# Will this change to a Trainium2 kernel pass its check?

The kernel runs 3 model parts in a row (starcoder3, gmlpb, pe) on the 8 cores of one Trainium2 chip. It is written with Tile and Bass and kept as a source tree under src/, which a build step joins into one file. The check builds it, runs it in the instruction-level simulator with the race detector on, and compares the outputs with a reference. The source before the change passes.

## The change

~~~diff
--- a/src/common/rope.py
+++ b/src/common/rope.py
@@ -1,33 +1,34 @@
 from src.common.banks import half
 from src.common.kit import ALU
-def table(s, raw, loaded, tiles, width, twice, wide, ring, out):
-    dve, pe = s.dve, s.pe
-    i, w = wide.take(dve)
+def tables(s, raws, loaded, tiles, width, twice, wides, ring, outs):
+    dve, pe, act, marks = s.dve, s.pe, s.act, []
     dve.wait(loaded)
-    if twice:
-        parts = [w[:, :, h * width : (h + 1) * width] for h in range(2)]
-    else:
-        v = w.rearrange("p t (h c two) -> p t h c two", h=2, two=2)
-        parts = [v[:, :, h, :, e] for h in range(2) for e in range(2)]
-    for part in parts:
-        mark = dve.mark(dve.e.tensor_copy(part, raw))
-    b, ps = ring.take(pe)
-    pe.wait(mark, s.m["ident"])
-    for t in range(tiles):
-        last = pe.e.transpose(half(ps)[:, t * 128 : (t + 1) * 128], w[:, t], s.c["ident"])
-    done = pe.mark(last)
-    wide.give(i, done)
-    dve.wait(done)
-    mark = dve.mark(dve.e.tensor_copy(out.rearrange("f (p t) -> f t p", t=tiles), half(ps)[:, : tiles * 128].rearrange("f (t p) -> f t p", t=tiles)))
-    ring.give(b, mark)
-    return mark
+    for raw, w in zip(raws, wides):
+        if twice:
+            parts = [w[:, :, h * width : (h + 1) * width] for h in range(2)]
+        else:
+            v = w.rearrange("p t (h c two) -> p t h c two", h=2, two=2)
+            parts = [v[:, :, h, :, e] for h in range(2) for e in range(2)]
+        for part in parts:
+            mark = dve.mark(dve.e.tensor_copy(part, raw))
+        marks.append(mark)
+    for w, out, mark in zip(wides, outs, list(marks)):
+        b, ps = ring.take(pe)
+        pe.wait(mark, s.m["ident"])
+        for t in range(tiles):
+            last = pe.e.transpose(half(ps)[:, t * 128 : (t + 1) * 128], w[:, t], s.c["ident"])
+        act.wait(pe.mark(last))
+        src = half(ps)[:, : tiles * 128].rearrange("f (t p) -> f t p", t=tiles)
+        marks.append(act.mark(act.e.copy(out.rearrange("f (p t) -> f t p", t=tiles), src)))
+        ring.give(b, marks[-1])
+    return marks
 def apply(s, rot, rot_ready, q, ready, cos, sin, tables, out, ring, temps):
     dve, pe, n = s.dve, s.pe, q.shape[1]
     b, ps = ring.take(pe)
     pe.wait(ready, rot_ready)
     turned = pe.mark(pe.e.matmul(ps[:, :n], lhsT=rot, rhs=q, start=True, stop=True))
     i, a = temps[0].take(dve)
-    dve.wait(ready, tables)
+    dve.wait(ready, *tables)
     m1 = dve.mark(dve.e.tensor_tensor(a[:, :n], q, cos, ALU.mult))
     j, c = temps[1].take(dve)
     dve.wait(turned)
--- a/src/pe/mlp.py
+++ b/src/pe/mlp.py
@@ -45,13 +45,12 @@
     bias = (s.c["ones"][96:97, :48], s.rows_c[96:97, :], s.m["ebd"])
     b, ps, mark = fold_halves(s, s.egot[:48], 48, 512, [s.m["egot", 0], s.m["egot", 1]], ring, bias)
     dve.wait(mark, s.m["els_m"], s.m["ex2s"], *s.m["down_over"])
-    halves = [slice(512 * j, 512 * j + 512) for j in range(2)]
-    for j, js in enumerate(halves):
-        marks.append(dve.mark(dve.e.tensor_tensor(s.y2[:, js], ps[64 * j : 64 * j + 48, :], s.elm[:, js], ALU.mult)))
-    ring.give(b, marks[1])
-    for j, js in enumerate(halves):
-        dve.wait(marks[j])
-        marks[j] = dve.mark(dve.e.tensor_tensor(s.y2[:, js], s.y2[:, js], s.ex2s.rearrange("p R f -> p (R f)")[:, js], ALU.add))
     out = s.all2[:, :].rearrange("(i s p) f -> s i p f", s=8, p=16)
+    for j in range(2):
+        js = slice(512 * j, 512 * j + 512)
+        m = dve.mark(dve.e.tensor_tensor(s.y2[:, js], ps[64 * j : 64 * j + 48, :], s.elm[:, js], ALU.mult))
+        dve.wait(m)
+        marks.append(dve.mark(dve.e.tensor_tensor(s.y2[:, js], s.y2[:, js], s.ex2s.rearrange("p R f -> p (R f)")[:, js], ALU.add)))
+    ring.give(b, m)
     s.m["all2"] = s.exchange.to_root("y2", lambda rank: out[rank], s.y2, marks)
 
--- a/src/pe/order.py
+++ b/src/pe/order.py
@@ -29,26 +29,24 @@
             attend.product(s, (u - 5) // 3, mr)
         if 2 <= u < 8:
             attend.turn(s, u - 2, tr)
-        if u in (3, 4):
-            down.own(s, u - 2, 0, 80, B(0), s.act)
-    attend.send(s, [s.m["folded", 1], s.m["folded", 2]])
+    attend.send(s, s.m["part_sent", 1])
     fill(s, 99)
     s.m["down_over"] = [(s.pe, s.pe.n)]
-    down.send_rows(s, 1)
     down.send(s, 4, after=s.m["emixall"])
     for t in range(3):
         out.tile(s, t, B(1, 2))
     out.send_stats(s)
     out.send_x2(s, B(3))
-    down.own(s, 3, 0, 80, B(0), s.act)
-    down.own(s, 4, 0, 80, B(0), s.act)
-    down.send_rows(s, 2)
+    for j in (1, 2, 3):
+        down.own(s, j, 0, 80, B(0, 5), s.act)
+    down.send_rows(s, 1)
     down.send(s, 5, after=s.m["eh2"])
     out.weight_sums(s, B(4))
     mlp.up(s, B(1, 2, 3, 4), lambda: out.statistics(s, [B(6), B(7)]))
     out.send_residual(s)
     mlp.down(s, B(4, 5, 6, 7))
-    down.own(s, 5, 0, 80, B(0), s.act)
-    down.send_rows(s, 3)
+    for j in (4, 5):
+        down.own(s, j, 0, 80, B(0, 5), s.act)
+    down.send_rows(s, 2)
     mlp.own(s, B(1, 2))
 
--- a/src/pe/plan.py
+++ b/src/pe/plan.py
@@ -30,7 +30,7 @@
     s.eraw = [g.take(f"eraw{i}", [128, TILES, 32]) for i in range(2)]
     q = region(s, "G", s.xown_byte, s.xown_byte + 4096)
     r = region(s, "G", s.xown_byte + 8192, s.q_byte)
-    s.ewide = Ring([r.take("ewide0", [128, TILES, 128])])
+    s.ewide = [r.take("ewide0", [128, TILES, 128]), region(s, "A", 17408).take("ewide1", [128, TILES, 128])]
     s.e_rope = [Ring([x.take(f"erope_{n}{i}", [128, T]) for i in range(2)]) for n, x in zip("sab", (q, q, r))]
     s.est, s.egot_st, s.etot = q.take("est", [128, TILES, 2], F32), q.take("egot_st", [128, 8, TILES, 2], F32), q.take("etot", [128, TILES, 2], F32)
     s.etmp = Ring([region(s, "A", 3072 * i).take(f"etmp{i}", [128, 2, T], F32) for i in range(2)])
--- a/src/pe/qkv.py
+++ b/src/pe/qkv.py
@@ -4,8 +4,7 @@
 from src.common.vectors import col
 from src.pe.config import N, SCALE, T, TILES
 def tables(s, ring):
-    for raw, out in zip(s.eraw, (s.ecos, s.esin)):
-        s.m["etables"] = rope.table(s, raw, s.m["etab"], TILES, 32, False, s.ewide, ring, out)
+    s.m["etables"] = rope.tables(s, s.eraw, s.m["etab"], TILES, 32, False, s.ewide, ring, (s.ecos, s.esin))
 def block(s, name, ring):
     pe = s.pe
     i, ps = ring.take(pe)
--- a/src/schedule.py
+++ b/src/schedule.py
@@ -1,7 +1,6 @@
 from contextlib import ExitStack
 from src.common import consts, vectors
 from src.common.banks import Banks
-from src.common.clock import Ring
 from src.common.kit import F32
 from src.common.plan import region
 from src.common.state import State
@@ -35,7 +34,7 @@
     s.eps, s.bq_scaled = g.take("eps", [128, 1], F32), g.take("bq_scaled", [128, 3], F32)
     s.ga, s.ba = g.take("ga", [128, 24]), g.take("ba", [128, 24])
     early = s.early = region(s, "A")
-    s.wide = Ring([early.take(f"wide{i}", [128, 5, 128]) for i in range(2)])
+    s.wide = [early.take(f"wide{i}", [128, 5, 128]) for i in range(2)]
     s.raw_tables = [early.take(n + "_raw", [128, 5, 64]) for n in ("cos", "sin")]
     first.place(s)
     out.place(s)
--- a/src/star/down.py
+++ b/src/star/down.py
@@ -3,15 +3,17 @@
 from src.common.plan import region
 from src.star.config import N, CHUNKS, TILES, D
 GROUPS = ((0, 1), (1, 2), (3, 3))
-ROWS = ((0, 1), (1, 2), (3, 2), (5, 1))
+ROWS = ((0, 1), (1, 3), (4, 2))
 def place(s):
     s.wd = region(s, "B").take("wd", [128, 6, D])
     e = region(s, "E")
     one = e.take("part1", [128, TILES, 1024])
     s.bd80 = region(s, "E").take("bd80", [80, D])
     s.part = [region(s, "E", 10240).take("part0", [128, TILES, 512]), one, e.take("part2", [128, TILES, 1536])]
-    s.got0 = region(s, "G", s.xown_byte).take("got0", [80, 8, 512])
-    s.got = region(s, "D").take("got", [80, 8, 1536])
+    s.got = [region(s, "G", s.xown_byte).take("got0", [80, 8, 512])]
+    s.got += [region(s, "D", 8192 * j).take(f"got{j + 1}", [80, 8, 512]) for j in range(3)]
+    s.got += [region(s, "E").take("got4", [80, 8, 512])]
+    s.got += [region(s, "B", 24576).take("got5", [80, 8, 512])]
     s.y0 = region(s, "C").take("y0", [80, D])
     s.all0 = [s.nc.dram_tensor(f"all0_{r}", [640, 512 * n], s.y0.dtype) for r, (_, n) in enumerate(ROWS)]
 def load(s, after):
@@ -41,23 +43,20 @@
     mark = clock.mark(clock.e.copy(out, ps) if clock is s.act else clock.e.tensor_copy(out, ps))
     ring.give(b, mark)
     s.m.setdefault(("partial", g), {})[j, t] = mark
-def _landing(s, j):
-    at = 512 * ((j - 1) % 3)
-    return s.got[:, :, at : at + 512] if j else s.got0
 def send(s, j, t0=0, n=TILES, after=None):
     g, first = next((i, f) for i, (f, w) in enumerate(GROUPS) if f <= j < f + w)
     at = slice(512 * (j - first), 512 * (j - first) + 512)
     marks = [m for (jj, t), m in s.m["partial", g].items() if jj == j and t0 <= t < t0 + n]
     if (j, t0) == (0, 0):
         marks.append(s.exchange.signal("free", [s.m["residual_sent"], *s.m["h_read"]]))
-    out = _landing(s, j)[16 * t0 : 16 * (t0 + n)]
+    out = s.got[j][16 * t0 : 16 * (t0 + n)]
     mark = s.exchange.scatter(f"dn{j}_{t0}", out, s.part[g][:, t0 : t0 + n, at], "R (S p) i f -> S (i p) R f", [*marks, after])
     s.m.setdefault(("got", j), []).append(mark)
     s.m.setdefault(("part_sent", g), []).append(s.exchange.read)
 def own(s, j, first, last, ring, clock):
     js = slice(j * 512, (j + 1) * 512)
     res = (s.c["ident"][:last, :last], s.x2s.rearrange("p R f -> p (R f)")[:last, js], s.m["x2b"])
-    b, ps, mark = fold(s, _landing(s, j), last, s.m["got", j], ring, [res])
+    b, ps, mark = fold(s, s.got[j], last, s.m["got", j], ring, [res])
     clock.wait(mark)
     out, src = s.y0[first:last, js], ps[first:last]
     done = clock.mark(clock.e.copy(out, src) if clock is s.act else clock.e.tensor_copy(out, src))
--- a/src/star/first.py
+++ b/src/star/first.py
@@ -29,11 +29,13 @@
     s.m["wq"] += [s.stream.load(s.wq[:, k], s.ins[N + "w_q"].rearrange("(p k) n -> p k n", p=128)[:, k])] * 6
 def _load_x(s, t):
     i, slot, free = s.x.open()
-    s.m["x"][t] = (i, slot, s.stream.load(slot, s.ins[N + "x"][t * 128 : (t + 1) * 128, :], free))
+    cuts = (0, D // 2, D) if t == 0 else (0, D)
+    src = s.ins[N + "x"][t * 128 : (t + 1) * 128, :]
+    s.m["x"][t] = (i, slot, [s.stream.load(slot[:, a:b], src[:, a:b], free) for a, b in zip(cuts, cuts[1:])])
 def stats(s, t):
     dve, act, (_, x, loaded), sm = s.dve, s.act, s.m["x"][t], s.ln_small[:, t]
-    dve.wait(loaded)
     for k in range(6):
+        dve.wait(loaded[-1] if k > 2 else loaded[0])
         last = dve.e.bn_stats(sm[:, 6 * k : 6 * k + 6], x[:, k * 512 : (k + 1) * 512])
     dve.wait(dve.mark(last))
     mv = dve.mark(dve.e.bn_aggr(sm[:, 36:38], sm[:, 0:36].rearrange("p (a b) -> p a b", b=6)))
@@ -41,7 +43,7 @@
     s.m["ln_sd", t] = act.mark(act.e.activation(sm[:, 38:39], sm[:, 37:38], ACT.Sqrt, bias=s.eps, scale=1.0))
 def sums_on_act(s, t):
     act, (_, x, loaded), sm = s.act, s.m["x"][t], s.ln_small[:, t]
-    act.wait(loaded)
+    act.wait(*loaded)
     act.wait(act.mark(act.e.activation(s.ln_junk, x, ACT.Copy, accum_out=sm[:, 40:41])))
     s.m["ln_sums"] = act.mark(act.e.activation(s.ln_junk, x, ACT.Square, accum_out=sm[:, 41:42]))
 def stats_from_sums(s, t):
--- a/src/star/order.py
+++ b/src/star/order.py
@@ -43,10 +43,8 @@
             vectors.turn(s, s.turn_ring)
             qkv.scale_bias(s)
         if k == 16:
-            for raw, o in zip(s.raw_tables, (s.cos, s.sin)):
-                s.m["tables"] = rope.table(s, raw, s.m["tables_raw"], 5, 64, True, s.wide, s.turn_ring, o)
+            s.m["tables"] = rope.tables(s, s.raw_tables, s.m["tables_raw"], 5, 64, True, s.wide, s.turn_ring, (s.cos, s.sin))
     out.load(s, s.pid["sp"])
-    up.load(s, 0, 12, [s.m["tables"], s.m["wkv_own"], (s.dve, s.m["xn", 4][1])])
     s.m["rows_gone"] = [(s.dve, s.dve.n), (s.pe, s.pe.n)]
     first.gain(s, 1, 4)
     qkv.send_kv(s, 0, *accs[3], B(3))
@@ -58,7 +56,7 @@
     qkv.send_kv(s, 1, *next(qkv.block(s, 1, None, accs)), accs)
     for part in qkv.block(s, 1, 0, accs):
         pass
-    up.load(s, 12, 24, [s.m["kv_all", 0], s.m["kv_all", 1]])
+    up.load(s, [*s.m["tables"], (s.dve, s.m["xn", 4][1]), s.m["kv_all", 0], s.m["kv_all", 1]])
     qkv.evacuate(s, 1, 0, *part, accs)
     qkv.rotate(s, 1, 0, s.flip_ring)
     qkv.receive_kv(s, 0)
--- a/src/star/up.py
+++ b/src/star/up.py
@@ -6,8 +6,8 @@
     s.wu = region(s, "A").take("wu", [128, 24, 768])
     q = region(s, "G", s.q_byte)
     s.hid = q.take("hid", [128, 6, T])
-def load(s, first, last, after):
-    s.m["wu"] = [*s.m.get("wu", []), *s.stream.slices(s.wu[:, first:last], rows(s.ins[N + "w_up"])[:, first:last], 4, after)]
+def load(s, after):
+    s.m["wu"] = s.stream.slices(s.wu, rows(s.ins[N + "w_up"]), 4, after)
 def block(s, c, m, ring):
     f, n = CHUNKS[c]
     t0, w = f * 128, n * 128
~~~

## Review

The diff places a second wide tile, ewide1, in region A at byte 17408 of src/pe/plan.py, in place of a one-slot ring. Which tiles of the pe stage does this file put in region A, at which bytes, and where do eraw, ewide0 and egot_st lie?

~~~text
$ cat -n src/pe/plan.py | sed -n '1,60p'
1	from src.common import softmax
2	from src.common.clock import Ring
3	from src.common.kit import F32, rows
4	from src.common.plan import region
5	from src.pe.config import N, T, D, TILES
6	def place(s):
7	    f, a, c, b = region(s, "F"), region(s, "A"), region(s, "C", 6144), region(s, "B")
8	    s.ew = {n: f.take("e" + n, [128, k, m]) for n, k, m in (("w_k", 8, 128), ("w_q", 8, 128), ("w_v", 8, 128), ("w_o", 8, 128), ("w_up", 8, 512), ("w_down", 4, D))}
9	    s.all1 = c.take("all1", [128, 4, 512])
10	    s.emixall = c.take("emixall", [128, 8, T])
11	    s.els = c.take("els", [128, 128])
12	    s.ehT, s.eh2, s.ex2s = a.take("ehT", [128, 8, T]), a.take("eh2", [128, 8, T]), a.take("ex2s", [48, 8, 128])
13	    s.eq, s.ek, s.evT = (a.take(n, [128, T]) for n in ("eq", "ek", "evT"))
14	    s.ev = a.take("ev", [128, TILES, 128])
15	    s.exn = Ring([a.take(f"exn{i}", [128, 512]) for i in range(3)])
16	    s.epT = Ring([a.take(f"epT{i}", [128, TILES, T]) for i in range(2)])
17	    s.e_soft = softmax.rings(a, "esm", T)
18	    s.emix, s.ehown = a.take("emix", [128, T]), a.take("ehown", [128, T])
19	    s.ex2, s.exown = a.take("ex2", [128, TILES, 128]), a.take("exown", [128, TILES, 128])
20	    s.ehid = a.take("ehid", [128, 4, T])
21	    s.ehn = Ring([a.take(f"ehn{i}", [128, 128]) for i in range(2)])
22	    s.ejunk = region(s, "F", 24 * 1024 + 1792).take("ejunk", [128, 128])
23	    s.epart, s.egot, s.y2 = b.take("epart", [128, TILES, D]), b.take("egot", [128, 8, D]), b.take("y2", [48, D])
24	    s.elm = region(s, "E", 28672).take("elm", [48, D])
25	    s.ebo = region(s, "F", 24 * 1024 + 1536).take("ebo", [1, 128])
26	    s.all2 = s.nc.dram_tensor("all2", [T, D], s.y2.dtype)
27	    s.out1 = s.nc.dram_tensor("out1", [512, 512], s.y2.dtype)
28	    g = region(s, "G", 2304, 4864)
29	    s.ecos, s.esin = g.take("ecos", [128, T]), g.take("esin", [128, T])
30	    s.eraw = [g.take(f"eraw{i}", [128, TILES, 32]) for i in range(2)]
31	    q = region(s, "G", s.xown_byte, s.xown_byte + 4096)
32	    r = region(s, "G", s.xown_byte + 8192, s.q_byte)
33	    s.ewide = Ring([r.take("ewide0", [128, TILES, 128])])
34	    s.e_rope = [Ring([x.take(f"erope_{n}{i}", [128, T]) for i in range(2)]) for n, x in zip("sab", (q, q, r))]
35	    s.est, s.egot_st, s.etot = q.take("est", [128, TILES, 2], F32), q.take("egot_st", [128, 8, TILES, 2], F32), q.take("etot", [128, TILES, 2], F32)
36	    s.etmp = Ring([region(s, "A", 3072 * i).take(f"etmp{i}", [128, 2, T], F32) for i in range(2)])
37	    s.espread = region(s, "A", 17408).take("espread", [128, 2, T], F32)
38	    s.egb, s.egw, s.evals = q.take("egb", [128, 8, 2]), q.take("egw", [128, 4, 2], F32), q.take("evals", [128, TILES, 2], F32)
39	    s.ehilo, s.erows = q.take("ehilo", [128, TILES, 2, 2]), region(s, "A", 14336).take("erows", [2, 2, T])
40	    s.esmall, s.eln = q.take("esmall", [128, 4, TILES], F32), q.take("eln", [128, TILES, 8], F32)
41	def load_early(s, after):
42	    st, ins = s.stream, s.ins
43	    s.m["etab"] = [st.load(r, ins[N + n].rearrange("(p t) w -> p t w", p=128), after) for n, r in zip(("cos", "sin"), s.eraw)]
44	    s.m["ebo"] = st.load(s.ebo, ins[N + "b_o"].unsqueeze(0))
45	    s.m["ebd"] = st.load(s.rows_c[96:97, :], ins[N + "b_down"].unsqueeze(0))
46	def load(s, names, after):
47	    s.sp.wait(after)
48	    for n in names:
49	        s.m["e", n] = s.stream.slices(s.ew[n], rows(s.ins[N + n]), 8)
50	def load_scale(s, out, name, after):
51	    s.m["e" + name] = s.stream.load(out, s.ins[N + name].partition_broadcast(out.shape[0]), [after])
52	def store_y1(s):
53	    s.m["out1"] = s.stream.load(s.out1[:, :].rearrange("(i p) f -> p i f", p=128), s.all1, [s.m["all1", 0], s.m["all1", 3]])
~~~

Line 37 puts espread at A 17408, and the order of takes on lines 12 to 15 likely puts the exn ring at the same bytes as ewide1. Where are exn, espread, ewide and etables written and read over the whole of src/, and where is pe qkv.tables called?

~~~text
$ grep -rnE '\bexn\b|espread|ewide|etables|qkv\.tables|erows|etmp|epT|e_soft|e_rope|egot_st|s\.got|early\b' src
src/pe/mlp.py:14:    rstd, shift = s.espread[:, 0], s.espread[:, 1]
src/pe/mlp.py:17:        i, tmp = s.etmp.take(dve)
src/pe/mlp.py:25:        s.etmp.give(i, mark)
src/pe/order.py:8:    qkv.tables(s, B(1, 2))
src/pe/plan.py:15:    s.exn = Ring([a.take(f"exn{i}", [128, 512]) for i in range(3)])
src/pe/plan.py:16:    s.epT = Ring([a.take(f"epT{i}", [128, TILES, T]) for i in range(2)])
src/pe/plan.py:17:    s.e_soft = softmax.rings(a, "esm", T)
src/pe/plan.py:33:    s.ewide = Ring([r.take("ewide0", [128, TILES, 128])])
src/pe/plan.py:34:    s.e_rope = [Ring([x.take(f"erope_{n}{i}", [128, T]) for i in range(2)]) for n, x in zip("sab", (q, q, r))]
src/pe/plan.py:35:    s.est, s.egot_st, s.etot = q.take("est", [128, TILES, 2], F32), q.take("egot_st", [128, 8, TILES, 2], F32), q.take("etot", [128, TILES, 2], F32)
src/pe/plan.py:36:    s.etmp = Ring([region(s, "A", 3072 * i).take(f"etmp{i}", [128, 2, T], F32) for i in range(2)])
src/pe/plan.py:37:    s.espread = region(s, "A", 17408).take("espread", [128, 2, T], F32)
src/pe/plan.py:39:    s.ehilo, s.erows = q.take("ehilo", [128, TILES, 2, 2]), region(s, "A", 14336).take("erows", [2, 2, T])
src/pe/plan.py:41:def load_early(s, after):
src/pe/enter.py:21:        slot, xn = s.exn.take(dve)
src/pe/enter.py:27:        s.exn.give(slot, done)
src/pe/attend.py:12:    s.m["ep", u] = softmax.rows(s, b, ps, T, mark, ring, s.e_soft, s.dve)
src/pe/attend.py:17:        s.epT_now, s.m["epT"] = s.epT.open(), []
src/pe/attend.py:18:    i, pT, credit = s.epT_now
src/pe/attend.py:20:    s.m["epT"].append(softmax.turn(s, *s.m["ep", u], TILES, pT[:, :, t * 128 : (t + 1) * 128], ring, clock, s.e_soft))
src/pe/attend.py:23:    slot, pT, _ = s.epT_now
src/pe/attend.py:25:    pe.wait(*s.m["epT"], s.m["ev"])
src/pe/attend.py:29:    s.epT.give(slot, done)
src/pe/qkv.py:8:        s.m["etables"] = rope.table(s, raw, s.m["etab"], TILES, 32, False, s.ewide, ring, out)
src/pe/qkv.py:26:    slot, q = s.e_rope[0].take(dve)
src/pe/qkv.py:30:    done = rope.apply(s, s.c["rot_pair"], s.m["rot_pair"], q, mark, s.ecos, s.esin, s.m["etables"], out, rot_ring, s.e_rope[1:])
src/pe/qkv.py:31:    s.e_rope[0].give(slot, done)
src/pe/out.py:25:    s.m["est"] = s.exchange.gather("est", s.egot_st, s.est, "R p i t -> S p R i t", [s.m["ex2", t] for t in range(TILES)])
src/pe/out.py:57:    norm.finish(s, s.egot_st, s.etot, s.esmall, TILES, D, s.m["est"])
src/pe/out.py:61:    s.m["spread"] = norm.spread(s, vals, s.ehilo, s.erows, s.espread, rings)
src/schedule.py:37:    early = s.early = region(s, "A")
src/schedule.py:38:    s.wide = Ring([early.take(f"wide{i}", [128, 5, 128]) for i in range(2)])
src/schedule.py:39:    s.raw_tables = [early.take(n + "_raw", [128, 5, 64]) for n in ("cos", "sin")]
src/star/down.py:13:    s.got0 = region(s, "G", s.xown_byte).take("got0", [80, 8, 512])
src/star/down.py:14:    s.got = region(s, "D").take("got", [80, 8, 1536])
src/star/down.py:46:    return s.got[:, :, at : at + 512] if j else s.got0
src/star/first.py:10:    s.wk, s.wv = s.early.take("wk", [128, 24, 32]), s.early.take("wv", [128, 24, 32])
src/star/first.py:13:    s.ln_small = s.early.take("ln_small", [128, TILES, 44], F32)
src/star/order.py:135:    eplan.load_early(s, up_over)
~~~

The grep showed exn taken in src/pe/enter.py lines 21 to 27, and qkv.tables called with banks 1 and 2 on line 8 of src/pe/order.py. What runs ahead of and behind that call, and where do enter's writes and the down calls of the hunk stand?

~~~text
$ cat -n src/pe/order.py | sed -n '1,60p'
1	from src.common import consts
2	from src.pe import attend, enter, mlp, out, plan, qkv
3	from src.star import down
4	from src.star.order import fill
5	def run(s):
6	    B = s.banks.ring
7	    consts.build_late(s)
8	    qkv.tables(s, B(1, 2))
9	    fill(s, 3)
10	    enter.own_columns(s, s.pid["pool"])
11	    plan.store_y1(s)
12	    enter.normalise(s, [B(i) for i in (1, 2, 3, 4)])
13	    for j in (1, 2, 3):
14	        down.send(s, j, after=s.m["all1", 0])
15	    big, small = B(1, 2), B(3, 4)
16	    sr, tr, mr = B(6, 7), B(3, 4), B(5)
17	    k, q = qkv.block(s, "w_k", big), qkv.block(s, "w_q", big)
18	    qkv.evacuate(s, "w_k", k, big, small)
19	    v = qkv.block(s, "w_v", big)
20	    qkv.evacuate(s, "w_q", q, big, small)
21	    qkv.evacuate(s, "w_v", v, big, small)
22	    for u in range(9):
23	        if u < 6:
24	            attend.scores(s, u, sr)
25	            attend.soften(s, u, sr)
26	        if u == 1:
27	            qkv.turn_v(s, small)
28	        if u in (5, 8):
29	            attend.product(s, (u - 5) // 3, mr)
30	        if 2 <= u < 8:
31	            attend.turn(s, u - 2, tr)
32	        if u in (3, 4):
33	            down.own(s, u - 2, 0, 80, B(0), s.act)
34	    attend.send(s, [s.m["folded", 1], s.m["folded", 2]])
35	    fill(s, 99)
36	    s.m["down_over"] = [(s.pe, s.pe.n)]
37	    down.send_rows(s, 1)
38	    down.send(s, 4, after=s.m["emixall"])
39	    for t in range(3):
40	        out.tile(s, t, B(1, 2))
41	    out.send_stats(s)
42	    out.send_x2(s, B(3))
43	    down.own(s, 3, 0, 80, B(0), s.act)
44	    down.own(s, 4, 0, 80, B(0), s.act)
45	    down.send_rows(s, 2)
46	    down.send(s, 5, after=s.m["eh2"])
47	    out.weight_sums(s, B(4))
48	    mlp.up(s, B(1, 2, 3, 4), lambda: out.statistics(s, [B(6), B(7)]))
49	    out.send_residual(s)
50	    mlp.down(s, B(4, 5, 6, 7))
51	    down.own(s, 5, 0, 80, B(0), s.act)
52	    down.send_rows(s, 3)
53	    mlp.own(s, B(1, 2))
~~~

Which engine writes the exn slots, which waits precede the write, and what would order it behind the transposes of ewide1?

~~~text
$ cat -n src/pe/enter.py | sed -n '1,45p'
1	from src.common import norm
2	from src.common.banks import half
3	from src.common.kit import ALU, ACT
4	from src.common.vectors import col
5	from src.pe.config import N, TILES
6	def own_columns(s, pid):
7	    from_ = s.all1[:, 0:TILES, s.ds((pid % 4) * 128, 128)]
8	    s.pool.wait(s.m["all1", 0], s.m["block1_over"])
9	    s.m["exown"] = s.pool.mark(s.pool.e.tensor_copy(s.exown, from_))
10	def normalise(s, rings):
11	    dve, pe, act = s.dve, s.pe, s.act
12	    dve.wait(s.m["all1", 0], s.m["block1_over"])
13	    for t in range(TILES):
14	        last = dve.e.bn_stats(s.eln[:, t, 0:6], s.all1[:, t])
15	    dve.wait(dve.mark(last))
16	    for t in range(TILES):
17	        last = dve.e.bn_aggr(s.eln[:, t, 6:8], s.eln[:, t, 0:6])
18	    norm.rsqrt(s, s.eln[:, :, 7], s.esmall[:, 0], s.esmall[:, 1], s.esmall[:, 2], [dve.mark(last)])
19	    banks = [r.take(pe) for r in rings]
20	    for t in range(TILES):
21	        slot, xn = s.exn.take(dve)
22	        mark = dve.mark(dve.e.tensor_scalar(xn, s.all1[:, t], s.eln[:, t, 6:7], s.esmall[:, 0, t : t + 1], ALU.subtract, ALU.mult))
23	        pe.wait(mark)
24	        for k in range(4):
25	            last = pe.e.transpose(half(banks[k][1])[:, t * 128 : (t + 1) * 128], xn[:, k * 128 : (k + 1) * 128], s.c["ident"])
26	        done = pe.mark(last)
27	        s.exn.give(slot, done)
28	    act.wait(s.m["block1_over"])
29	    s.m["ehT"] = [None] * 8
30	    for k in range(4):
31	        e = dve if k % 2 else act
32	        e.wait(done)
33	        for kk in (k, k + 4):
34	            out, src, g, b = s.ehT[:, kk], half(banks[k][1])[:, :384], col(s, N + "g_a", kk), col(s, N + "b_a", kk)
35	            ins = act.e.activation(out, src, ACT.Identity, bias=b, scale=g) if e is act else dve.e.tensor_scalar(out, src, g, b, ALU.mult, ALU.add)
36	            s.m["ehT"][kk] = e.mark(ins)
37	        rings[k].give(banks[k][0], s.m["ehT"][k + 4])
~~~

Plan lines 12 to 15 put exn0 at A 17408, the byte of ewide1; enter line 22 writes it on dve after waits on all1 and block1_over, with no wait on the transposes printed. What sets block1_over, and which tiles share regions A, B, D and E?

~~~text
$ grep -rnE 'block1_over|up_over|region\(s, "[ABDE]"|down_over|m\["x"\]|"tables"|wkv_own|part_sent|"folded"|def rsqrt|kv_all|x2s|"all1"' src
src/pe/mlp.py:37:            clock.wait(done, *s.m["down_over"])
src/pe/mlp.py:47:    dve.wait(mark, s.m["els_m"], s.m["ex2s"], *s.m["down_over"])
src/pe/mlp.py:54:        marks[j] = dve.mark(dve.e.tensor_tensor(s.y2[:, js], s.y2[:, js], s.ex2s.rearrange("p R f -> p (R f)")[:, js], ALU.add))
src/pe/order.py:14:        down.send(s, j, after=s.m["all1", 0])
src/pe/order.py:34:    attend.send(s, [s.m["folded", 1], s.m["folded", 2]])
src/pe/order.py:36:    s.m["down_over"] = [(s.pe, s.pe.n)]
src/pe/plan.py:7:    f, a, c, b = region(s, "F"), region(s, "A"), region(s, "C", 6144), region(s, "B")
src/pe/plan.py:9:    s.all1 = c.take("all1", [128, 4, 512])
src/pe/plan.py:12:    s.ehT, s.eh2, s.ex2s = a.take("ehT", [128, 8, T]), a.take("eh2", [128, 8, T]), a.take("ex2s", [48, 8, 128])
src/pe/plan.py:24:    s.elm = region(s, "E", 28672).take("elm", [48, D])
src/pe/plan.py:36:    s.etmp = Ring([region(s, "A", 3072 * i).take(f"etmp{i}", [128, 2, T], F32) for i in range(2)])
src/pe/plan.py:37:    s.espread = region(s, "A", 17408).take("espread", [128, 2, T], F32)
src/pe/plan.py:39:    s.ehilo, s.erows = q.take("ehilo", [128, TILES, 2, 2]), region(s, "A", 14336).take("erows", [2, 2, T])
src/pe/plan.py:53:    s.m["out1"] = s.stream.load(s.out1[:, :].rearrange("(i p) f -> p i f", p=128), s.all1, [s.m["all1", 0], s.m["all1", 3]])
src/pe/enter.py:8:    s.pool.wait(s.m["all1", 0], s.m["block1_over"])
src/pe/enter.py:12:    dve.wait(s.m["all1", 0], s.m["block1_over"])
src/pe/enter.py:28:    act.wait(s.m["block1_over"])
src/pe/out.py:27:    s.m["ex2s"] = s.exchange.scatter("ex2", s.ex2s, s.ex2, "R (S p) i f -> S (i p) R f", [s.m["ex2", t] for t in range(TILES)])
src/schedule.py:37:    early = s.early = region(s, "A")
src/common/norm.py:3:def rsqrt(s, v, y, t, w, ready=()):
src/common/norm.py:14:def rsqrt1(s, v, y, t, w, sign=1.0):
src/gmlp/pos.py:12:        clock.wait(done, s.m["residual_sent"], s.m["h_read"], s.m["folded", 0])
src/gmlp/order.py:38:    eplan.load(s, ("w_up", "w_down"), s.m["all1", 0])
src/gmlp/order.py:41:    s.m["block1_over"] = [(s.pe, s.pe.n), (s.dve, s.dve.n), (s.act, s.act.n)]
src/gmlp/gate.py:64:        s.m["all1", first] = s.exchange.gather(f"y1_{first}", out, in_, "R (i p) f -> S (R p) i f", [ready], p=16)
src/gmlp/plan.py:5:    f, c, a = region(s, "F"), region(s, "C", 6144), region(s, "A")
src/gmlp/plan.py:8:    d = region(s, "D")
src/gmlp/plan.py:19:    s.rows_a, s.rows_c = d.take("rows_a", [128, 1024]), region(s, "D", 28672).take("rows_c", [128, 1024])
src/gmlp/plan.py:20:    s.y1 = region(s, "D", 27648).take("y1", [64, 512])
src/gmlp/plan.py:29:def load_second(s, up_over, quiet):
src/gmlp/plan.py:31:    s.sp.wait(*up_over)
src/star/down.py:8:    s.wd = region(s, "B").take("wd", [128, 6, D])
src/star/down.py:9:    e = region(s, "E")
src/star/down.py:11:    s.bd80 = region(s, "E").take("bd80", [80, D])
src/star/down.py:12:    s.part = [region(s, "E", 10240).take("part0", [128, TILES, 512]), one, e.take("part2", [128, TILES, 1536])]
src/star/down.py:14:    s.got = region(s, "D").take("got", [80, 8, 1536])
src/star/down.py:21:    s.m["x2s"] = s.exchange.scatter("x2", s.x2s, s.x2, "R (S p) i f -> S (i p) R f", [s.m["x2", t] for t in range(TILES)])
src/star/down.py:24:    x = s.x2s.rearrange("p R f -> p (R f)")
src/star/down.py:25:    s.dve.wait(s.m["x2s"], s.m["bd80"])
src/star/down.py:38:    over = (s.m["mixall_read"], s.m.get("x2b"), s.m["part_sent", 0] if g == 2 else None)
(72 lines in all)
~~~

The grep was cut short at 40 lines; it showed block1_over on line 41 of src/gmlp/order.py as pe, dve and act counts, and bd80 at E 0; the diff's context has part1 as the first take of E. Which waits do send and send_rows set, and when is bd80 read against got4 at E 0?

~~~text
$ cat -n src/star/down.py | sed -n '1,80p'
1	from src.common.fold import fold
2	from src.common.kit import ALU, rows
3	from src.common.plan import region
4	from src.star.config import N, CHUNKS, TILES, D
5	GROUPS = ((0, 1), (1, 2), (3, 3))
6	ROWS = ((0, 1), (1, 2), (3, 2), (5, 1))
7	def place(s):
8	    s.wd = region(s, "B").take("wd", [128, 6, D])
9	    e = region(s, "E")
10	    one = e.take("part1", [128, TILES, 1024])
11	    s.bd80 = region(s, "E").take("bd80", [80, D])
12	    s.part = [region(s, "E", 10240).take("part0", [128, TILES, 512]), one, e.take("part2", [128, TILES, 1536])]
13	    s.got0 = region(s, "G", s.xown_byte).take("got0", [80, 8, 512])
14	    s.got = region(s, "D").take("got", [80, 8, 1536])
15	    s.y0 = region(s, "C").take("y0", [80, D])
16	    s.all0 = [s.nc.dram_tensor(f"all0_{r}", [640, 512 * n], s.y0.dtype) for r, (_, n) in enumerate(ROWS)]
17	def load(s, after):
18	    s.m["bd80"] = s.stream.load(s.bd80, s.ins[N + "b_down"].partition_broadcast(80), after)
19	    s.m["wd"] = s.stream.slices(s.wd, rows(s.ins[N + "w_down"]), 1)
20	def send_residual(s):
21	    s.m["x2s"] = s.exchange.scatter("x2", s.x2s, s.x2, "R (S p) i f -> S (i p) R f", [s.m["x2", t] for t in range(TILES)])
22	    s.m["residual_sent"] = s.exchange.read
23	def add_bias(s):
24	    x = s.x2s.rearrange("p R f -> p (R f)")
25	    s.dve.wait(s.m["x2s"], s.m["bd80"])
26	    s.m["x2b"] = s.dve.mark(s.dve.e.tensor_tensor(x, x, s.bd80, ALU.add))
27	def partial(s, j, t, ring, clock):
28	    pe = s.pe
29	    g = next(i for i, (f, n) in enumerate(GROUPS) if f <= j < f + n)
30	    at = 512 * (j - GROUPS[g][0])
31	    c = next(i for i, (f, n) in enumerate(CHUNKS) if f <= t < f + n)
32	    b, ps = ring.take(pe)
33	    pe.wait(s.m["hid", c])
34	    for k in range(6):
35	        pe.wait(s.m["wd"][k])
36	        last = pe.e.matmul(ps, lhsT=s.hid[:, k, t * 128 : (t + 1) * 128], rhs=s.wd[:, k, j * 512 : (j + 1) * 512], start=k == 0, stop=k == 5)
37	    done = pe.mark(last)
38	    over = (s.m["mixall_read"], s.m.get("x2b"), s.m["part_sent", 0] if g == 2 else None)
39	    clock.wait(done, *over)
40	    out = s.part[g][:, t, at : at + 512]
41	    mark = clock.mark(clock.e.copy(out, ps) if clock is s.act else clock.e.tensor_copy(out, ps))
42	    ring.give(b, mark)
43	    s.m.setdefault(("partial", g), {})[j, t] = mark
44	def _landing(s, j):
45	    at = 512 * ((j - 1) % 3)
46	    return s.got[:, :, at : at + 512] if j else s.got0
47	def send(s, j, t0=0, n=TILES, after=None):
48	    g, first = next((i, f) for i, (f, w) in enumerate(GROUPS) if f <= j < f + w)
49	    at = slice(512 * (j - first), 512 * (j - first) + 512)
50	    marks = [m for (jj, t), m in s.m["partial", g].items() if jj == j and t0 <= t < t0 + n]
51	    if (j, t0) == (0, 0):
52	        marks.append(s.exchange.signal("free", [s.m["residual_sent"], *s.m["h_read"]]))
53	    out = _landing(s, j)[16 * t0 : 16 * (t0 + n)]
54	    mark = s.exchange.scatter(f"dn{j}_{t0}", out, s.part[g][:, t0 : t0 + n, at], "R (S p) i f -> S (i p) R f", [*marks, after])
55	    s.m.setdefault(("got", j), []).append(mark)
56	    s.m.setdefault(("part_sent", g), []).append(s.exchange.read)
57	def own(s, j, first, last, ring, clock):
58	    js = slice(j * 512, (j + 1) * 512)
59	    res = (s.c["ident"][:last, :last], s.x2s.rearrange("p R f -> p (R f)")[:last, js], s.m["x2b"])
60	    b, ps, mark = fold(s, _landing(s, j), last, s.m["got", j], ring, [res])
61	    clock.wait(mark)
62	    out, src = s.y0[first:last, js], ps[first:last]
63	    done = clock.mark(clock.e.copy(out, src) if clock is s.act else clock.e.tensor_copy(out, src))
64	    ring.give(b, done)
65	    s.m["folded", j] = mark
66	    s.m["y0", j] = [*s.m.get(("y0", j), []), done]
67	def send_rows(s, r):
68	    f, w = ROWS[r]
69	    out = s.all0[r][:, :].rearrange("(i s p) f -> s i p f", s=8, p=16)
70	    ready = [s.m["y0", j] for j in range(f, f + w)]
71	    s.m["all0", r] = s.exchange.to_root(f"y0_{r}", lambda rank: out[rank], s.y0[:, f * 512 : (f + w) * 512], ready)
~~~

Down lines 38 to 56 have part1 wait on x2b, hence on the read of bd80, and part_sent hold exchange.read. Line 5 of src/gmlp/plan.py, from the grep, also opens region A, and enter waits on block1_over before writing there, while tables does not. Which gmlp tile holds A 17408 to 18176?

~~~text
$ cat -n src/gmlp/plan.py | sed -n '1,55p'
1	from src.common.kit import BF, F32, rows
2	from src.common.plan import region
3	from src.gmlp.config import N
4	def place(s):
5	    f, c, a = region(s, "F"), region(s, "C", 6144), region(s, "A")
6	    s.win = [f.take("win0", [128, 4, 3072]), a.take("win1", [128, 4, 3072])]
7	    s.wout = [c.take("wout0", [128, 12, 512]), a.take("wout1", [128, 12, 512])]
8	    d = region(s, "D")
9	    s.wpos_raw = d.take("wpos_raw", [128, 4, 512])
10	    old = region(s, "G", s.xown_byte)
11	    s.posT = [old.take(f"posT{b}", [128, 4, 512]) for b in (0, 1)]
12	    s.gX = d.take("gX", [64, 512], F32)
13	    s.gxn, s.ghT = d.take("gxn", [64, 512]), d.take("ghT", [128, 4, 64])
14	    s.uv = d.take("uv", [128, 1536])
15	    s.sv, s.mixed = d.take("sv", [128, 4, 192]), d.take("mixed", [128, 4, 192])
16	    s.gate, s.gpT = d.take("gate", [64, 8, 192]), d.take("gpT", [128, 12, 64])
17	    s.gs = [d.take(f"gs{b}", [128, 192]) for b in (0, 1)]
18	    s.bs = [d.take(f"bs{b}", [128, 192]) for b in (0, 1)]
19	    s.rows_a, s.rows_c = d.take("rows_a", [128, 1024]), region(s, "D", 28672).take("rows_c", [128, 1024])
20	    s.y1 = region(s, "D", 27648).take("y1", [64, 512])
21	    s.gsm, s.gtmp = d.take("gsm", [128, 48], F32), d.take("gtmp", [64, 512], F32)
22	    s.bin_rows, s.bout_rows = [s.rows_a, s.rows_c], [s.rows_a[96:97, :512], s.rows_a[96:97, 512:]]
23	def load_first(s, after):
24	    st, ins = s.stream, s.ins
25	    s.m["win", 0] = st.slices(s.win[0], rows(ins[N + "w_in0"]), 1, after)
26	    s.m["wout", 0] = st.slices(s.wout[0], rows(ins[N + "w_out0"]), 6)
27	def _rows(s, out, b):
28	    return [s.stream.load(out[32 * i : 32 * i + 1, :], b[i * 1024 : (i + 1) * 1024].unsqueeze(0)) for i in range(3)]
29	def load_second(s, up_over, quiet):
30	    st, ins = s.stream, s.ins
31	    s.sp.wait(*up_over)
32	    s.m["bin", 0] = _rows(s, s.rows_a, ins[N + "b_in0"])
33	    s.sp.wait(*quiet)
34	    s.m["wpos", 0] = st.load(s.wpos_raw, rows(ins[N + "w_pos0"]))
35	    s.m["bout"] = [st.load(s.bout_rows[b], ins[N + f"b_out{b}"].unsqueeze(0)) for b in (0, 1)]
36	    s.m["gsbs"] = []
37	    for b in (0, 1):
38	        s.m["gsbs"] += [st.load(s.gs[b], ins[N + f"g_s{b}"].partition_broadcast(128)), st.load(s.bs[b], ins[N + f"b_s{b}"].partition_broadcast(128))]
39	    load_win1(s, (0, 1), None)
40	def load_win1(s, ks, after):
41	    s.sp.wait(after)
42	    w = rows(s.ins[N + "w_in1"])
43	    for k in ks:
44	        s.m.setdefault(("win", 1), []).append(s.stream.load(s.win[1][:, k : k + 1], w[:, k : k + 1]))
45	def load_rest1(s):
46	    s.m["bin", 1] = _rows(s, s.rows_c, s.ins[N + "b_in1"])
47	    s.m["wpos", 1] = s.stream.load(s.wpos_raw, rows(s.ins[N + "w_pos1"]), s.m["pos_turned", 0])
48	    s.m["wout", 1] = s.stream.slices(s.wout[1], rows(s.ins[N + "w_out1"]), 6)
~~~

Lines 5 to 6 put win1 first in A, so its k=2 slab (4 x 3072 two-byte values, 6144 bytes each) spans 12288 to 18432 and holds ewide1's bytes. What does src/gmlp/order.py run on win1 before tables?

~~~text
$ cat -n src/gmlp/order.py | sed -n '1,60p'
1	from src.gmlp import enter, gate, plan, pos
2	from src.pe import plan as eplan
3	from src.star import down
4	from src.star.order import fill
5	def run(s):
6	    ring, big = s.banks.ring(1, 2), s.banks.ring(3, 4)
7	    x, ready = s.y0[:64, :512], list(s.m["y0", 0])
8	    for b in (0, 1):
9	        enter.norm_in(s, b, x, ready)
10	        fill(s, 2)
11	        if b == 0:
12	            down.own(s, 0, 64, 80, s.down_ring, s.act)
13	        enter.turn(s, b, ring)
14	        enter.project(s, b, big)
15	        if b == 0:
16	            win0_over = (s.pe, s.pe.n)
17	        pos.turn(s, b, ring, s.act)
18	        enter.send_side(s, b)
19	        if b == 0:
20	            plan.load_win1(s, (2,), s.m["sv"])
21	        else:
22	            eplan.load(s, ("w_o",), s.m["sv"])
23	        fill(s, 4 if b else 3)
24	        gate.mix(s, b, big)
25	        if b == 0:
26	            plan.load_win1(s, (3,), s.m["gate"])
27	            plan.load_rest1(s)
28	        fill(s, 2)
29	        out = (s.gX, s.y1)[b]
30	        ready = [gate.leave(s, b, ring, x, out)]
31	        if b == 0:
32	            down.send_rows(s, 0)
33	            s.sp.wait(win0_over, (s.pe, s.pe.n))
34	            eplan.load(s, ("w_k", "w_q"), None)
35	        x = out
36	    eplan.load(s, ("w_v",), s.m["gate"])
37	    gate.send(s, ready[0])
38	    eplan.load(s, ("w_up", "w_down"), s.m["all1", 0])
39	    eplan.load_scale(s, s.els, "ls_a", None)
40	    eplan.load_scale(s, s.elm, "ls_m", None)
41	    s.m["block1_over"] = [(s.pe, s.pe.n), (s.dve, s.dve.n), (s.act, s.act.n)]
~~~

The lines show project for b=1 ahead of mix, leave and two fill calls (4 and 2), but not which engine waits inside mix and leave. Within src/star, where the earlier listing was cut, what do fill and the users of wkv_own, kv_all, tables, the x marks and regions B and E look like?

~~~text
$ grep -rnE 'wkv_own|m\["x"\]|"kv_all"|x2s"|region\(s, "|def fill|partial\(|m\["tables"|m\["wu"\]|mixall_read|fill_work|work' src/star
src/star/down.py:8:    s.wd = region(s, "B").take("wd", [128, 6, D])
src/star/down.py:9:    e = region(s, "E")
src/star/down.py:11:    s.bd80 = region(s, "E").take("bd80", [80, D])
src/star/down.py:12:    s.part = [region(s, "E", 10240).take("part0", [128, TILES, 512]), one, e.take("part2", [128, TILES, 1536])]
src/star/down.py:13:    s.got0 = region(s, "G", s.xown_byte).take("got0", [80, 8, 512])
src/star/down.py:14:    s.got = region(s, "D").take("got", [80, 8, 1536])
src/star/down.py:15:    s.y0 = region(s, "C").take("y0", [80, D])
src/star/down.py:21:    s.m["x2s"] = s.exchange.scatter("x2", s.x2s, s.x2, "R (S p) i f -> S (i p) R f", [s.m["x2", t] for t in range(TILES)])
src/star/down.py:25:    s.dve.wait(s.m["x2s"], s.m["bd80"])
src/star/down.py:27:def partial(s, j, t, ring, clock):
src/star/down.py:38:    over = (s.m["mixall_read"], s.m.get("x2b"), s.m["part_sent", 0] if g == 2 else None)
src/star/first.py:7:    f, b, d = region(s, "F"), region(s, "B"), region(s, "D")
src/star/first.py:12:    s.ln_junk = region(s, "D", 18432).take("ln_junk", [128, D])
src/star/first.py:15:    s.m["x"], s.m["wq"] = {}, []
src/star/first.py:32:    s.m["x"][t] = (i, slot, s.stream.load(slot, s.ins[N + "x"][t * 128 : (t + 1) * 128, :], free))
src/star/first.py:34:    dve, act, (_, x, loaded), sm = s.dve, s.act, s.m["x"][t], s.ln_small[:, t]
src/star/first.py:43:    act, (_, x, loaded), sm = s.act, s.m["x"][t], s.ln_small[:, t]
src/star/first.py:55:    dve, (i, x, _), sm = s.dve, s.m["x"][t], s.ln_small[:, t]
src/star/first.py:62:    i, x, _ = s.m["x"][t]
src/star/norm2.py:9:    t = region(s, "G", 2304, 2304 + 2560)
src/star/norm2.py:15:    s.h2 = region(s, "D").take("h2", [128, TILES, 8, 3, 128])
src/star/order.py:47:                s.m["tables"] = rope.table(s, raw, s.m["tables_raw"], 5, 64, True, s.wide, s.turn_ring, o)
src/star/order.py:49:    up.load(s, 0, 12, [s.m["tables"], s.m["wkv_own"], (s.dve, s.m["xn", 4][1])])
src/star/order.py:61:    up.load(s, 12, 24, [s.m["kv_all", 0], s.m["kv_all", 1]])
src/star/order.py:107:    s.m["mixall_read"] = [(s.pe, s.pe.n)]
src/star/order.py:120:    down.load(s, [s.m["h2", 4], *s.m["mixall_read"], *(s.m["acc", 1, j] for j in range(3)), s.m["vT", 1], s.m["kv_read", 1]])
src/star/order.py:128:                down.partial(s, 0, t, s.down_ring, (s.dve, s.act)[t % 2])
src/star/order.py:132:        down.partial(s, 0, t, s.down_ring, (s.dve, s.act)[t % 2])
src/star/order.py:141:def fill(s, n):
src/star/order.py:146:        down.partial(s, j, t, s.down_ring, s.act)
src/star/up.py:6:    s.wu = region(s, "A").take("wu", [128, 24, 768])
src/star/up.py:7:    q = region(s, "G", s.q_byte)
src/star/up.py:10:    s.m["wu"] = [*s.m.get("wu", []), *s.stream.slices(s.wu[:, first:last], rows(s.ins[N + "w_up"])[:, first:last], 4, after)]
src/star/up.py:18:        pe.wait(s.m["wu"][k])
src/star/attend.py:7:    f = region(s, "F")
src/star/attend.py:11:    e = region(s, "E")
src/star/qkv.py:14:    s.x2s = region(s, "G", at).take("x2s", [80, 8, 384])
src/star/qkv.py:15:    c = region(s, "B", 18432)
src/star/qkv.py:16:    s.wkv_own = c.take("wkv_own", [128, 24, 64])
src/star/qkv.py:22:        s.m["wkv_own"] = s.dve.mark(s.dve.e.tensor_copy(s.wkv_own[:, :, 32 * i : 32 * i + 32], w))
(47 lines in all)
~~~

Line 146 of src/star/order.py passes s.act to each partial that fill starts, so dve gains no wait there; line 22 of src/star/qkv.py makes wkv_own a dve count. Which engines carry norm.rsqrt, called in enter.normalise between all1's wait and the exn write, and does dve wait on act there?

~~~text
$ cat -n src/common/norm.py | sed -n '1,40p'
1	from src.common.kit import BF, F32, I32, ALU, AX, EPS
2	SEED, C0, C1 = float(0x5F1FFFF9), 1.68191391, 0.703952253
3	def rsqrt(s, v, y, t, w, ready=()):
4	    d = s.dve
5	    d.wait(*ready)
6	    chain = lambda ins: d.wait(d.mark(ins))
7	    chain(d.e.tensor_scalar(v, v, EPS, None, ALU.add))
8	    chain(d.e.tensor_scalar(t.bitcast(I32), v.bitcast(I32), 1, None, ALU.logical_shift_right))
9	    chain(d.e.tensor_scalar(y.bitcast(I32), t.bitcast(I32), -1.0, SEED, ALU.mult, ALU.add))
10	    for c0, c1 in ((C0, C1), (1.5, 0.5)):
11	        chain(d.e.tensor_tensor(t, y, y, ALU.mult))
12	        chain(d.e.scalar_tensor_tensor(t, v, -c1, t, ALU.mult, ALU.mult))
13	        chain(d.e.scalar_tensor_tensor(y, t, c0, y, ALU.add, ALU.mult))
14	def rsqrt1(s, v, y, t, w, sign=1.0):
15	    d = s.dve
16	    chain = lambda ins: d.wait(d.mark(ins))
17	    d.e.tensor_scalar(w[:, 0:1], v, -C1 * sign, -C1 * EPS, ALU.mult, ALU.add)
18	    d.e.tensor_scalar(w[:, 1:2], v, -0.5 * sign, -0.5 * EPS, ALU.mult, ALU.add)
19	    chain(d.e.tensor_scalar(v, v, sign, EPS, ALU.mult, ALU.add))
20	    chain(d.e.tensor_scalar(t.bitcast(I32), v.bitcast(I32), 1, None, ALU.logical_shift_right))
21	    chain(d.e.tensor_scalar(y.bitcast(I32), t.bitcast(I32), -1.0, SEED, ALU.mult, ALU.add))
22	    for i, c0 in enumerate((C0, 1.5)):
23	        chain(d.e.tensor_scalar(t, y, y, w[:, i : i + 1], ALU.mult, ALU.mult))
24	        chain(d.e.scalar_tensor_tensor(y, t, c0, y, ALU.add, ALU.mult))
25	def finish1(s, got, c, width, arrived):
26	    d = s.dve
27	    d.wait(arrived)
28	    chain = lambda ins: d.wait(d.mark(ins))
29	    chain(d.e.tensor_reduce(c[:, 0:2], got.rearrange("p R t -> p t R"), AX.X, ALU.add))
30	    chain(d.e.tensor_scalar(c[:, 0:2], c[:, 0:2], 1.0 / width, None, ALU.mult))
31	    chain(d.e.scalar_tensor_tensor(c[:, 2:3], c[:, 0:1], c[:, 0:1], c[:, 1:2], ALU.mult, ALU.subtract))
32	    rsqrt1(s, c[:, 2:3], c[:, 3:4], c[:, 4:5], c[:, 5:7], -1.0)
33	def finish(s, got, tot, small, n, width, arrived):
34	    d = s.dve
35	    d.wait(arrived)
36	    d.wait(d.mark(d.e.tensor_reduce(tot, got.rearrange("p R i t -> p i t R"), AX.X, ALU.add)))
37	    d.wait(d.mark(d.e.tensor_scalar(tot, tot, 1.0 / width, None, ALU.mult)))
38	    var, y, t, w = (small[:, i, :n] for i in range(4))
39	    d.wait(d.mark(d.e.tensor_tensor(t, tot[:, :, 0], tot[:, :, 0], ALU.mult)))
40	    m = d.mark(d.e.tensor_tensor(var, tot[:, :, 1], t, ALU.subtract))
~~~

Lines 3 to 13 answer it: rsqrt runs on s.dve alone and waits for its own marks, not for act or pe. Line 8 of src/pe/order.py is followed by fill. Does fill in src/star/order.py, from line 141 in the listing, add any dve wait between tables and normalise?

~~~text
$ cat -n src/star/order.py | sed -n '104,152p'
104	        norm2.send_stats(s, t)
105	        if t:
106	            norm2.normalise(s, t - 1)
107	    s.m["mixall_read"] = [(s.pe, s.pe.n)]
108	    attention_over = [(s.pe, s.pe.n), (s.dve, s.dve.n), (s.act, s.act.n), (s.pool, s.pool.n), *s.m["mix_read"]]
109	    ring = B(2, 3, 4)
110	    up.block(s, 0, 0, ring)
111	    norm2.turn(s, 2, s.flip_ring)
112	    norm2.normalise(s, 4)
113	    up.block(s, 0, 1, ring)
114	    norm2.turn(s, 3, s.flip_ring)
115	    up.block(s, 0, 2, ring)
116	    norm2.turn(s, 4, s.flip_ring)
117	    down.send_residual(s)
118	    for m in range(3, 6):
119	        up.block(s, 0, m, ring)
120	    down.load(s, [s.m["h2", 4], *s.m["mixall_read"], *(s.m["acc", 1, j] for j in range(3)), s.m["vT", 1], s.m["kv_read", 1]])
121	    gplan.load_first(s, attention_over)
122	    down.add_bias(s)
123	    s.down_ring = B(5, 6, 7, 0)
124	    for m in range(6):
125	        up.block(s, 1, m, ring)
126	        if m == 4:
127	            for t in range(2):
128	                down.partial(s, 0, t, s.down_ring, (s.dve, s.act)[t % 2])
129	            down.send(s, 0, 0, 2)
130	    up_over = [(s.pe, s.pe.n), (s.act, s.act.n)]
131	    for t in (2, 3):
132	        down.partial(s, 0, t, s.down_ring, (s.dve, s.act)[t % 2])
133	    down.send(s, 0, 2, 2)
134	    gplan.load_second(s, up_over, s.m["got", 0])
135	    eplan.load_early(s, up_over)
136	    s.bulk = iter([(0, 4)] + [(j, t) for j in range(1, 6) for t in range(5)])
137	    fill(s, 1)
138	    down.send(s, 0, 4, 1)
139	    fill(s, 2)
140	    down.own(s, 0, 0, 64, s.down_ring, s.act)
141	def fill(s, n):
142	    for _ in range(n):
143	        j, t = next(s.bulk, (None, None))
144	        if j is None:
145	            return
146	        down.partial(s, j, t, s.down_ring, s.act)
~~~

Lines 141 to 146 answer no: fill calls down.partial with s.act each time, and nothing there gives dve a wait. Does take have a two-byte default, and does wait on the clock add waits for the marks given?

~~~text
$ grep -rnE 'def (region|take|give|open|wait|mark)\b|class |wait_ge|self\.(at|end|byte|n|free|seen|next)\b|dtype=|itemsize|nbytes|return (i|slot)\b' src/common
src/common/clock.py:1:class Count:
src/common/clock.py:3:        self.name, self.sem, self.n = name, tc.alloc_semaphore(name), 0
src/common/clock.py:8:        self.n += by
src/common/clock.py:9:        return (self, self.n)
src/common/clock.py:10:class Clock(Count):
src/common/clock.py:13:        self.e, self.seen = engine, {}
src/common/clock.py:14:    def wait(self, *marks):
src/common/clock.py:22:            if self.seen.get(count.name, 0) < n:
src/common/clock.py:23:                self.e.wait_ge(count.sem, n)
src/common/clock.py:24:                self.seen[count.name] = n
src/common/clock.py:25:    def mark(self, ins):
src/common/clock.py:27:class Ring:
src/common/clock.py:29:        self.slots, self.credit, self.n = slots, [[] for _ in slots], 0
src/common/clock.py:30:    def take(self, clock):
src/common/clock.py:33:        return i, slot
src/common/clock.py:34:    def open(self):
src/common/clock.py:35:        i = self.n % len(self.slots)
src/common/clock.py:36:        self.n += 1
src/common/clock.py:39:        return i, self.slots[i], marks
src/common/clock.py:40:    def give(self, i, *marks):
src/common/arena.py:4:class Arena:
src/common/arena.py:11:    def at(self, name, byte, shape, dtype=BF):
src/common/arena.py:21:class Region:
src/common/arena.py:24:    def take(self, name, shape, dtype=BF):
src/common/banks.py:2:class Banks:
src/common/banks.py:8:class BankRing:
src/common/banks.py:10:        self.banks, self.ids, self.n = banks, ids, 0
src/common/banks.py:11:    def take(self, clock):
src/common/banks.py:12:        i = self.ids[self.n % len(self.ids)]
src/common/banks.py:13:        self.n += 1
src/common/banks.py:17:        return i, self.banks.ap[i]
src/common/banks.py:18:    def give(self, i, *marks):
src/common/stream.py:3:class Stream:
src/common/stream.py:5:        self.sp, self.n = sp, 0
src/common/stream.py:9:        lane = self.n % RING
src/common/stream.py:13:        self.n += 1
src/common/state.py:6:class State:
src/common/plan.py:12:def region(s, span, first=0, last=None):
src/common/exchange.py:6:class Exchange:
src/common/exchange.py:8:        self.tc, self.pool, self.n = tc, pool, 0
(45 lines in all)
~~~

The listing shows explicit wait_ge calls for marks on clock.py lines 14 to 24 and a BF default on arena.py line 24; it does not print the byte arithmetic, so adjacent packing stays likely, though espread at 17408 fits it. Does the check report the unordered access that these lines point to?

## Verdict

1. The change places ewide1 (128 x 3 x 128, 768 bytes per row) at A 17408, and rope.tables leaves the result copy to act.
2. plan.py 12-15: 6144 (ehT) + 6144 (eh2) + 2048 (ex2s) + 3 x 768 (eq, ek, evT) + 768 (ev) = 17408, so exn0 likely starts on ewide1's bytes.
3. Before, the wide tile was ewide0 in G, and dve waited for the transposes before copying each result.
4. Now pe transposes ewide1 and act alone waits for that mark. enter.py 21-22 takes exn0 and writes it on dve. Its waits are all1, block1_over and dve's own marks (line 15 and rsqrt's chain). gmlp/order.py 37 and 41 send y1 and fix block1_over before pe/order.py 8 runs tables; norm.py 3-13 is dve alone; fill (star/order.py 141-146) uses s.act. No printed dve wait covers the transposes, so pe's read and dve's write are unordered: this weighs most and should fire.
5. win1 k=2 (12288 to 18432) also holds these bytes; whether dve waited on project's pe work inside gate stays open.
6. got4 over part1: emixall likely carries part_sent from each core; bd80 is covered by x2b (down.py 38). attend.send and exchange were unread, so this stays open.
7. up.load drops wkv_own, a dve count (star/qkv.py 22); the later dve mark of xn likely covers it. got5, x2s, the x waits of stats and sums_on_act and the queues stay open.

Forecast: data race.

## The check

~~~text
tile_stack_starcoder3_gmlpb_pe.py: 39 modules, 1702 lines
E   concourse.bass_interp.WorkerRaceCondition: Worker process crashed during simulation: 1 (exit code 1), 2 (exit code 1), 5 (exit code 1), 7 (exit code 1), 8 (exit code 1)
E   Worker 1 raised bass_rust.RaceCondition: Single-core race (core 0)
E   WRITE(timed_kernel/exn0_249) without proper synchronization with prior op READ(timed_kernel/ewide1_282) which is PE instruction #1240, but this WRITE is only synchronized with PE instructions through #1236.
E   Prior Instruction I-22102 :  PE Matmult wait:S[dve]>=281 out=[dt.bfloat16@bank2_set:[[1024, 128], [1, 128]]] in=[dt.bfloat16@timed_kernel/ident_102_set:[[128, 128], [1, 128]], dt.bfloat16@timed_kernel/ewide1_282_set:[[384, 128], [1, 128]]] start_tensor_calc=True stop_tensor_calc=True is_transpose=True tile_size=(128, 128) tile_position=(0, 0)  layer=timed_kernel
E   Current Instruction I-22169 : DVE TensorScalarPtr wait:S[dve]>=292 out=[dt.bfloat16@timed_kernel/exn0_249_set:[[512, 128], [1, 512]]] in=[dt.bfloat16@timed_kernel/all1_239_set:[[2048, 128], [1, 512]], dt.float32@timed_kernel/eln_301_set+6:[[24, 128], [1, 1]], dt.float32@timed_kernel/esmall_300_set:[[12, 128], [1, 1]]] op0=AluOpType.subtract reverse0=False op1=AluOpType.mult reverse1=False apply_transpose=False is_tensor_scalar_addr=False is_scalar_tensor_tensor=False is_tensor_tensor_scan=False negate_second_output=False  update:S[dve]++1 layer=timed_kernel
E   Prior READ AP: PhysicalAccessPattern(ap=[[384, 128], [1, 128]], offset=0, dtype=dt.bfloat16, dynamic_ap_info=None, memref='timed_kernel/ewide1_282', memsetref='timed_kernel/ewide1_282_set', shape_register=None, bass_ap=None)
E   Current WRITE AP: PhysicalAccessPattern(ap=[[512, 128], [1, 512]], offset=0, dtype=dt.bfloat16, dynamic_ap_info=None, memref='timed_kernel/exn0_249', memsetref='timed_kernel/exn0_249_set', shape_register=None, bass_ap=None)
E   Shadow view of prior READ:1210
E   Shadow view of current WRITE:1783
E   Prior Instruction Traceback:
E     File "test_sim_stack_starcoder3_gmlpb_pe.py", line 1161, in test_tile_stack_starcoder3_gmlpb_pe
E       _rtest()
E     File "test_sim_stack_starcoder3_gmlpb_pe.py", line 867, in test_tile_stack_starcoder3_gmlpb_pe
E       _ret = tile_stack_starcoder3_gmlpb_pe_kernel(tc, ins, outs)
E     File "src/main.py:17, in tile_stack_starcoder3_gmlpb_pe_kernel
E       schedule__run(tc, {k: whole(v) for k, v in ins.items()}, [whole(o) for o in outs])
E     File "src/schedule.py:25, in schedule__run
E       pe_order__run(s)
E     File "src/pe/order.py:8, in pe_order__run
E       pe_qkv__tables(s, B(1, 2))
E     File "src/pe/qkv.py:7, in pe_qkv__tables
E       s.m["etables"] = common_rope__tables(s, s.eraw, s.m["etab"], pe_config__TILES, 32, False, s.ewide, ring, (s.ecos, s.esin))
E     File "src/common/rope.py:19, in common_rope__tables
E       last = pe.e.transpose(common_banks__half(ps)[:, t * 128 : (t + 1) * 128], w[:, t], s.c["ident"])
E   Current Instruction Traceback:
E     File "test_sim_stack_starcoder3_gmlpb_pe.py", line 1161, in test_tile_stack_starcoder3_gmlpb_pe
E       _rtest()
E     File "test_sim_stack_starcoder3_gmlpb_pe.py", line 867, in test_tile_stack_starcoder3_gmlpb_pe
E       _ret = tile_stack_starcoder3_gmlpb_pe_kernel(tc, ins, outs)
E     File "src/main.py:17, in tile_stack_starcoder3_gmlpb_pe_kernel
E       schedule__run(tc, {k: whole(v) for k, v in ins.items()}, [whole(o) for o in outs])
E     File "src/schedule.py:25, in schedule__run
E       pe_order__run(s)
E     File "src/pe/order.py:12, in pe_order__run
E       pe_enter__normalise(s, [B(i) for i in (1, 2, 3, 4)])
E     File "src/pe/enter.py:22, in pe_enter__normalise
E       mark = dve.mark(dve.e.tensor_scalar(xn, s.all1[:, t], s.eln[:, t, 6:7], s.esmall[:, 0, t : t + 1], common_kit__ALU.subtract, common_kit__ALU.mult))
E   caused by RuntimeError: in instruction I-22169: OpDebugInfo(OpDebugInfoData { op_name: None, tensorizer_id: None, filename: Some("tile_stack_starcoder3_gmlpb_pe.py"), lineno: Some(1392), bass_funcname: Some("pe_enter__normalise"), kernel_name: Some("test_tile_stack_starcoder3_gmlpb_pe:timed_kernel"), 
E   (The other workers' errors are in this exception's `raised`, and on stderr.)
1 failed
~~~

## Finding the cause

The check names the race: dve's write of exn0 at enter.py line 22 against pe's read of ewide1 at rope.py line 19, with pe synchronized through 1236 against 1240. Do the other crashed workers in check.log report a race as well?

~~~text
$ grep -rnE 'RaceCondition|WRITE\(|READ\(|Worker [0-9]+ raised|potentially|uninitialized' check.log
33:bass_rust.RaceCondition: Single-core race (core 6)
95:bass_rust.RaceCondition: Single-core race (core 4)
157:bass_rust.RaceCondition: Single-core race (core 1)
219:bass_rust.RaceCondition: Single-core race (core 0)
281:bass_rust.RaceCondition: Single-core race (core 7)
339:E   concourse.bass_interp.WorkerRaceCondition: Worker process crashed during simulation: 1 (exit code 1), 2 (exit code 1), 5 (exit code 1), 7 (exit code 1), 8 (exit code 1)
340:E   Worker 1 raised bass_rust.RaceCondition: Single-core race (core 0)
341:E   WRITE(timed_kernel/exn0_249) without proper synchronization with prior op READ(timed_kernel/ewide1_282) which is PE instruction #1240, but this WRITE is only synchronized with PE instructions through #1236.
~~~

The race lies between a dve write and pe reads that act has waited for, so a wait on the act marks in etables is the candidate cure. How does Clock.wait treat lists, own-engine marks and counts already seen, on the lines the earlier listing cut out?

~~~text
$ cat -n src/common/clock.py | sed -n '1,45p'
1	class Count:
2	    def __init__(self, tc, name):
3	        self.name, self.sem, self.n = name, tc.alloc_semaphore(name), 0
4	    def add(self, ins, by=1):
5	        ins.then_inc(self.sem, by)
6	        return self.expect(by)
7	    def expect(self, by):
8	        self.n += by
9	        return (self, self.n)
10	class Clock(Count):
11	    def __init__(self, tc, engine, name):
12	        super().__init__(tc, name)
13	        self.e, self.seen = engine, {}
14	    def wait(self, *marks):
15	        for mark in marks:
16	            if mark is None:
17	                continue
18	            if isinstance(mark, list):
19	                self.wait(*mark)
20	                continue
21	            count, n = mark
22	            if self.seen.get(count.name, 0) < n:
23	                self.e.wait_ge(count.sem, n)
24	                self.seen[count.name] = n
25	    def mark(self, ins):
26	        return self.add(ins)
27	class Ring:
28	    def __init__(self, slots):
29	        self.slots, self.credit, self.n = slots, [[] for _ in slots], 0
30	    def take(self, clock):
31	        i, slot, marks = self.open()
32	        clock.wait(*marks)
33	        return i, slot
34	    def open(self):
35	        i = self.n % len(self.slots)
36	        self.n += 1
37	        marks, self.credit[i] = self.credit[i], None
38	        assert marks is not None, "the slot's last readers come later in the program"
39	        return i, self.slots[i], marks
40	    def give(self, i, *marks):
41	        self.credit[i] = [*(self.credit[i] or []), *marks]
~~~

The grep prints the pair, exn0 against ewide1, for core 0 alone; for cores 1, 4, 6 and 7 it prints a single-core race without the tiles. Clock.wait takes nested lists and skips counts already seen, on clock.py lines 14 to 24. Does the kernel pass once dve waits for the act copies of the tables before it writes exn0?

The race detector names dve's write of exn0 (enter.py line 22) against pe's transpose read of ewide1 (rope.py line 19), pe instruction 1240, while the write is synchronized with pe only through 1236. The changed plan.py line 33 puts ewide1 at A 17408, where exn0 lies. The old rope.table had dve wait for each transpose; the new rope.tables gives that wait to act. After it, dve waits for all1, block1_over (counts fixed in gmlp before the tables) and its own marks, so its write may overtake the transposes. The act copies follow act's wait for each transpose, and their marks stand in s.m["etables"]. A dve wait for those marks ahead of normalise restores the order, keeps both wide tiles and leaves the copies on act.

~~~diff
--- a/src/pe/enter.py
+++ b/src/pe/enter.py
@@ -9,7 +9,7 @@
     s.m["exown"] = s.pool.mark(s.pool.e.tensor_copy(s.exown, from_))
 def normalise(s, rings):
     dve, pe, act = s.dve, s.pe, s.act
-    dve.wait(s.m["all1", 0], s.m["block1_over"])
+    dve.wait(s.m["all1", 0], s.m["block1_over"], s.m["etables"])
     for t in range(TILES):
         last = dve.e.bn_stats(s.eln[:, t, 0:6], s.all1[:, t])
     dve.wait(dve.mark(last))
~~~

The race between exn0 and ewide1 should disappear, because dve's wait on the act copies carries act's wait on the pe transposes. The kernel then likely passes; got4 in E, got5 in B and the reordered sends are parts whose guards were not fully read and could still raise another failure.

~~~text
tile_stack_starcoder3_gmlpb_pe.py: 39 modules, 1702 lines
Relative error of output 0 in the simulator: 5.228e-03
Relative error of output 1 in the simulator: 7.730e-03
Relative error of output 2 in the simulator: 8.410e-03
1 passed
~~~

## Why

The change to src/pe/plan.py places ewide1 at byte 17408 of region A, where the takes of lines 12 to 15 also put exn0. The new rope.tables leaves the wait for pe's transposes to act. In src/pe/enter.py, dve then wrote exn0 after waits on all1, block1_over and its own marks, none covering the transposes of ewide1. The check raised RaceCondition: the write was synchronized with pe through instruction 1236, the read was 1240. With only s.m["etables"], which holds the marks of act's copies among others, added to that dve wait, the check passed. In these runs, exn0's write raced where ewide1 shared its bytes and only act had waited for the transposes; it held once dve waited for act's copies, and before the change, with pe's wide tile in G and dve waiting for the transposes itself.

Read before the verdict: src/pe/plan.py:1-60, src/pe/order.py:1-60, src/pe/enter.py:1-45, src/star/down.py:1-80, src/gmlp/plan.py:1-55, src/gmlp/order.py:1-60, src/common/norm.py:1-40, src/star/order.py:104-152.
